# Will this change to a Trainium2 kernel pass its check?

The kernel runs 3 model parts in a row (nemotron, olmoe, olmo) on the 8 cores of one Trainium2 chip. It is written with Tile and Bass and kept as a source tree under src/, which a build step joins into one file. The check builds it, runs it in the instruction-level simulator with the race detector on, and compares the outputs with a reference. The source before the change passes.

## The change

~~~diff
--- a/src/common/arena.py
+++ b/src/common/arena.py
@@ -1,10 +1,12 @@
 from src.common.base import SIZE
+from src.common.stages import ORDER
 KB = 1024
 BANK = 2 * KB
 CONST = (0, 15 * KB)
 SCRATCH = (15 * KB, 8 * KB)
 ACTS = (23 * KB, 36 * KB)
 WEIGHTS = (59 * KB, 148 * KB)
+LENT = (23 * KB + 19200, 32768 - 19200, "MOE_DOWN3")
 def width(shape, dtype):
     n = SIZE[dtype]
     for d in shape[1:]:
@@ -14,7 +16,8 @@
     def __init__(self, tc, sbuf, psum):
         self.tc, self.sbuf, self.psum = tc, sbuf, psum
         self.next_const, self.next_scratch = CONST[0], SCRATCH[0]
-        self.held = [(WEIGHTS[0], WEIGHTS[0] + WEIGHTS[1], -1)]
+        lent, size, stage = LENT
+        self.held = [(lent, lent + size, ORDER[stage]), (WEIGHTS[0], sum(WEIGHTS), -1)]
     def const(self, name, shape, dtype):
         at = self.next_const
         self.next_const += width(shape, dtype)
@@ -31,11 +34,11 @@
     def weight(self, name, shape, dtype, last, done):
         size, best = width(shape, dtype), None
         for i, (start, _, _) in enumerate(self.held):
-            j, free = i, -1
-            while j < len(self.held) and self.held[j][0] < start + size:
-                free = max(free, self.held[j][2])
+            j, end, free = i, start, -1
+            while j < len(self.held) and self.held[j][0] == end < start + size:
+                end, free = self.held[j][1], max(free, self.held[j][2])
                 j += 1
-            if self.held[j - 1][1] >= start + size and (best is None or free < best[0]):
+            if end >= start + size and (best is None or free < best[0]):
                 best = (free, start, i, j)
         free, start, i, j = best
         if free > done:
--- a/src/common/stages.py
+++ b/src/common/stages.py
@@ -3,6 +3,6 @@
 for _e in range(3):
     _NAMES += [f"MOE_GATE{_e + 1}", f"MOE_DOWN{_e}", f"MOE_UP{_e + 1}"]
 _NAMES += ["MOE_DOWN3"]
-_NAMES += ["OLMO_QKV", "OLMO_KEYS", "OLMO_VALUES", "OLMO_O", "OLMO_UP", "OLMO_DOWN"]
+_NAMES += ["OLMO_QKV", *(f"OLMO_{what}{i}" for what in ("KEYS", "VALUES") for i in range(4)), "OLMO_O", "OLMO_UP", "OLMO_DOWN"]
 ORDER = {name: i for i, name in enumerate(_NAMES)}
 
--- a/src/olmo/cache.py
+++ b/src/olmo/cache.py
@@ -7,7 +7,7 @@
 def loads(k, name, last):
     src = k.ins["olmo_" + name].rearrange("b h (s i) e -> (h s) b (i e)", i=BLOCKS)
     for i in range(PIECES):
-        k.stream.add(f"o_{name}{i}", src[:, i * N : (i + 1) * N, :], last)
+        k.stream.add(f"o_{name}{i}", src[:, i * N : (i + 1) * N, :], f"{last}{i}")
 def turn_keys(k, piece):
     nc, t, steps, banks = k.nc, k.stream[f"o_k_past{piece}"], [], [k.arena.bank(f"o_kt{piece}_{n}", [P, 2, BLOCKS * P], BF16, n) for n in range(4)]
     for n, i in enumerate(range(0, N, 2)):
--- a/src/olmo/layer.py
+++ b/src/olmo/layer.py
@@ -4,7 +4,7 @@
 from src.common.matmul import warm
 from src.olmo import attend, cache, final, mlp, oproj, plan, qkv
 from src.olmo.config import B, CHUNKS, HEADS, OWN, ROWS
-BESIDE_ATTENTION = "o_w_up1"
+BESIDE_ATTENTION = "o_w_up0"
 class State:
     pass
 def loads(k):
@@ -38,13 +38,14 @@
     attend.clear(k, s)
     for i in range(cache.PIECES):
         attend.scores(k, s, i)
-    k.stream.fill("OLMO_KEYS", BESIDE_ATTENTION)
+        k.stream.fill(f"OLMO_KEYS{i}", BESIDE_ATTENTION)
     attend.head_norms(k, s)
     attend.turn_scores(k, s)
     attend.softmax(k, s)
     attend.turn_probs(k, s)
     for i in range(cache.PIECES):
         attend.mix(k, s, i)
+        k.stream.fill(f"OLMO_VALUES{i}", BESIDE_ATTENTION)
     attend.send(k, s)
     warm(k, 60, 7)
     oproj.project(k, s)
--- a/src/olmo/plan.py
+++ b/src/olmo/plan.py
@@ -2,6 +2,6 @@
 PROBS, PROBS_BF, PROBS_T, NEW, MIX, PAY, RSTD = 5120, 7168, 8192, 3072, 3456, 3648, 3840
 X2, X2_BF, SILU, HID, SEND = 9216, 12288, 13824, 14592, 15360
 SQUARE2, GAINED, OWN = 16896, 17088, 17472
-MIX_ALL, Y_ALL, RECV, LAST = 23424, 24960, 26624, 28160
-ROWS, OUT = 29696, 19328
+MIX_ALL, Y_ALL, RECV, LAST = 34304, 17664, 5120, 6656
+ROWS, OUT = 13824, 9216
 
~~~

## Review

The diff lends bytes 23 KB + 19200 up to 23 KB + 32768 of the ACTS region to weights after stage MOE_DOWN3, and it rewrites the search in weight. This read opens src/common/arena.py, the first file of the diff: how do act, weight and held place tiles and keep the list ordered?

~~~text
$ cat -n src/common/arena.py | sed -n '1,70p'
1	from src.common.base import SIZE
2	KB = 1024
3	BANK = 2 * KB
4	CONST = (0, 15 * KB)
5	SCRATCH = (15 * KB, 8 * KB)
6	ACTS = (23 * KB, 36 * KB)
7	WEIGHTS = (59 * KB, 148 * KB)
8	def width(shape, dtype):
9	    n = SIZE[dtype]
10	    for d in shape[1:]:
11	        n *= d
12	    return -(-n // 32) * 32
13	class Arena:
14	    def __init__(self, tc, sbuf, psum):
15	        self.tc, self.sbuf, self.psum = tc, sbuf, psum
16	        self.next_const, self.next_scratch = CONST[0], SCRATCH[0]
17	        self.held = [(WEIGHTS[0], WEIGHTS[0] + WEIGHTS[1], -1)]
18	    def const(self, name, shape, dtype):
19	        at = self.next_const
20	        self.next_const += width(shape, dtype)
21	        assert self.next_const <= CONST[0] + CONST[1], name
22	        return self.sbuf.tile(shape, dtype, name=name, offset=at)
23	    def scratch(self, name, shape, dtype):
24	        size = width(shape, dtype)
25	        at = self.next_scratch if self.next_scratch + size <= SCRATCH[0] + SCRATCH[1] else SCRATCH[0]
26	        self.next_scratch = at + size
27	        return self.sbuf.tile(shape, dtype, name=name, offset=at)
28	    def act(self, name, shape, dtype, at):
29	        assert at % 32 == 0 and at + width(shape, dtype) <= ACTS[1], (name, at, width(shape, dtype))
30	        return self.sbuf.tile(shape, dtype, name=name, offset=ACTS[0] + at)
31	    def weight(self, name, shape, dtype, last, done):
32	        size, best = width(shape, dtype), None
33	        for i, (start, _, _) in enumerate(self.held):
34	            j, free = i, -1
35	            while j < len(self.held) and self.held[j][0] < start + size:
36	                free = max(free, self.held[j][2])
37	                j += 1
38	            if self.held[j - 1][1] >= start + size and (best is None or free < best[0]):
39	                best = (free, start, i, j)
40	        free, start, i, j = best
41	        if free > done:
42	            return None
43	        rest = [(start + size, self.held[j - 1][1], self.held[j - 1][2])] if self.held[j - 1][1] > start + size else []
44	        self.held[i:j] = [(start, start + size, last)] + rest
45	        return self.sbuf.tile(shape, dtype, name=name, offset=start)
46	    def bank(self, name, shape, dtype, bank):
47	        assert width(shape, dtype) <= BANK and 0 <= bank < 8, (name, shape)
48	        return self.psum.tile(shape, dtype, name=name, offset=bank * BANK)
~~~

Lines 29-30 place act tiles at 23 KB plus their offset; lines 31-45 keep held sorted, with a remainder taking its own piece's stage. The lent range is therefore ACTS offsets 19200 to 32768, and byte reuse must be ordered. This grep follows the name act: which act tiles are there over the whole of src?

~~~text
$ grep -rnE '\.act\(|act = |ACTS' src
src/nemotron/down.py:13:    send, weights = k.arena.act(f"n_send{j}", [P, 8, T], BF16, plan.SEND[j]), {m: k.stream[f"n_wd{m // 3}"] for m in range(j * 8, j * 8 + 8)}
src/nemotron/output.py:5:    nc, act = k.nc, k.arena.act
src/nemotron/layer.py:31:    act = k.arena.act
src/nemotron/ln.py:7:    s.x = k.arena.act("nx", [TILE, TILES, D], BF16, plan.X)
src/nemotron/ln.py:17:    waste = k.arena.act("n_waste", [TILE, D], BF16, plan.H)
src/nemotron/ln.py:35:        h = k.arena.act(f"nh{step}{part}", [P, b - a, T], BF16, plan.H + (c0 + a) * T * 2)
src/nemotron/up.py:28:        t = k.arena.act(f"n_shift{b}", [P, 2, T], F32, plan.SHIFT + b * 1536)
src/nemotron/up.py:45:        v, hid = k.arena.act(f"n_v{b}", [P, n, T], F32, plan.UP_TEMP[b % 2]), k.arena.act(f"n_hid{b}", [P, n, T], BF16, plan.HID + b * 768)
src/nemotron/attend.py:42:    out = k.arena.act(f"n_mix{h}", [P, T], BF16, plan.MIX[h])
src/nemotron/oproj.py:28:        send, w = k.arena.act(f"n_sendo{j}", [P, 8, T], BF16, plan.SEND_O[j]), k.stream[f"n_wo{j}"]
src/nemotron/oproj.py:37:        m = k.arena.act(f"n_middle{j}", [P, T], F32, plan.MIDDLE + j * 768)
src/nemotron/oproj.py:55:    s.plain, s.square = (k.arena.act(f"n_{n}", [P, OWN, T], F32, at) for n, at in (("plain", plan.PLAIN), ("square", plan.SQUARE)))
src/common/arena.py:6:ACTS = (23 * KB, 36 * KB)
src/common/arena.py:29:        assert at % 32 == 0 and at + width(shape, dtype) <= ACTS[1], (name, at, width(shape, dtype))
src/common/arena.py:30:        return self.sbuf.tile(shape, dtype, name=name, offset=ACTS[0] + at)
src/olmoe/experts.py:25:    g, s.silu = k.arena.act(f"e_g{e}", [P, HID, T], F32, plan.GATE[e % 2]), k.arena.act(f"e_si{e}", [P, HID, T], BF16, plan.SILU[e % 2])
src/olmoe/experts.py:30:    u, hid = k.arena.act(f"e_u{e}", [P, HID, T], F32, plan.UPPED[e % 2]), k.arena.act(f"e_h{e}", [P, HID, T], BF16, plan.HID[e % 2])
src/olmoe/attend.py:14:    s.key = k.arena.act("e_key", [T, T], F32, plan.KEY_ROW)
src/olmoe/combine.py:14:    w, act = [OWN * (t1 - t0) for t0, t1 in PARTS], k.arena.act
src/olmoe/combine.py:22:    ps, y = k.arena.bank(f"e_fold{part}", [P, OWN, t1 - t0], F32, 4 + part), k.arena.act(f"e_yo{part}", [P, OWN, t1 - t0], BF16, plan.Y[part])
src/olmoe/combine.py:29:    nc, act = k.nc, k.arena.act
src/olmoe/qkv.py:23:        g = k.arena.act(f"e_xg{c}", [P, T], BF16, plan.GAINED[j] + c % 8 * 256)
src/olmoe/oproj.py:11:    s.x_own = k.arena.act("e_xown", [P, OWN, T], BF16, plan.X_OWN)
src/olmoe/oproj.py:16:        send, steps = k.arena.act(f"e_sendo{j}", [P, 8, T], BF16, plan.SEND_O[j]), []
src/olmo/final.py:27:    nc, act = k.nc, k.arena.act
src/olmo/mlp.py:21:    si, s.hid = k.arena.act("o_si", [P, UP, B], BF16, plan.SILU), k.arena.act("o_hid", [P, UP, B], BF16, plan.HID)
src/olmo/mlp.py:25:    nc, send = k.nc, k.arena.act("o_send", [P, 8, CHUNKS, ROWS], BF16, plan.SEND)
src/olmo/attend.py:9:    s.prod, s.ps = k.arena.act("o_prod", [P, HEADS, B], F32, plan.PROD), k.arena.bank("o_st", [P, BLOCKS, B, HEADS], F32, 3)
src/olmo/attend.py:15:    nc, st = k.nc, k.arena.act("o_st32", [P, BLOCKS, B], F32, plan.SCORES_T)
src/olmo/attend.py:32:    p = k.arena.act("o_p", [B, HEADS, BLOCKS, HALF], F32, plan.PROBS)
src/olmo/attend.py:33:    s.probs, s.prob_new = k.arena.act("o_pb", [B, BLOCKS, HEADS, HALF], BF16, plan.PROBS_BF), scratch("o_pn", [B, HEADS], BF16)
src/olmo/attend.py:48:    s.pt = k.arena.act("o_pt16", [P, BLOCKS, B, HEADS], BF16, plan.PROBS_T)
src/olmo/attend.py:59:    s.own = k.arena.act("o_new32", [P, HEADS, B], F32, plan.NEW)
src/olmo/attend.py:66:    out = k.arena.act("o_mix16", [P, HEADS, B], BF16, plan.MIX)
~~~

The first read showed that weight takes a stage in last and refuses a place whose stage is above done. This grep follows the diff's calls fill and stream.add: where are they over src, and with which stage?

~~~text
$ grep -rnE '\.fill\(|stream\.add\(|class Stream|def loads|ORDER|\.weight\(' src
src/nemotron/down.py:7:def loads(k, blocks, parts=1):
src/nemotron/down.py:10:        k.stream.add(f"n_wd{b}", src[:, :, b * 3 * P : (b + 1) * 3 * P], "NEM_DOWN", parts)
src/nemotron/layer.py:10:def loads(k):
src/nemotron/layer.py:48:    k.stream.fill("NEM_O", BESIDE_MLP)
src/nemotron/layer.py:50:    k.stream.fill("NEM_UP", BESIDE_MLP)
src/nemotron/up.py:8:def loads(k):
src/nemotron/up.py:11:        k.stream.add(f"n_wup{j}", src[:, j * 8 : j * 8 + 8, :], "NEM_UP")
src/nemotron/attend.py:6:ORDER = (2, 0, 1)
src/nemotron/attend.py:10:    for h in ORDER:
src/nemotron/attend.py:47:    a, b, c = ORDER
src/nemotron/qkv.py:6:def loads(k):
src/nemotron/qkv.py:8:    k.stream.add("n_wk", by_row("w_k"), "NEM_QKV")
src/nemotron/qkv.py:9:    k.stream.add("n_wv", by_row("w_v"), "NEM_QKV")
src/nemotron/qkv.py:11:        k.stream.add(f"n_wq{i}", by_row("w_q")[:, i * 6 : i * 6 + 6, :], "NEM_QKV")
src/nemotron/oproj.py:7:def loads(k):
src/nemotron/oproj.py:10:        k.stream.add(f"n_wo{j}", src[:, :, j * 8 * P : (j + 1) * 8 * P], "NEM_O")
src/schedule.py:29:        k.stream.fill("START", nemotron.BESIDE_ATTENTION)
src/common/stages.py:7:ORDER = {name: i for i, name in enumerate(_NAMES)}
src/common/stream.py:3:from src.common.stages import ORDER
src/common/stream.py:6:class Stream:
src/common/stream.py:11:        self.queue.append((name, src, ORDER[last], parts))
src/common/stream.py:17:            t = self.k.arena.weight(name, list(src.shape), BF16, last, ORDER[done])
src/olmoe/experts.py:6:def loads(k):
src/olmoe/experts.py:11:                k.stream.add(f"e_{n}{e}{i}", rows(n, e)[:, i * 8 : i * 8 + 8, :], f"MOE_{n[2:].upper()}{e}")
src/olmoe/experts.py:14:            k.stream.add(f"e_w_down{e}{b}", rows("w_down", e)[:, :, b * width : (b + 1) * width], f"MOE_DOWN{e}")
src/olmoe/layer.py:10:def loads(k):
src/olmoe/layer.py:35:    k.stream.fill("NEM_DOWN")
src/olmoe/layer.py:43:    k.stream.fill("NEM_DOWN")
src/olmoe/layer.py:45:    k.stream.fill("MOE_QKV")
src/olmoe/layer.py:57:    k.stream.fill("MOE_O")
src/olmoe/layer.py:68:        k.stream.fill(f"MOE_GATE{e}")
src/olmoe/layer.py:73:            k.stream.fill(f"MOE_DOWN{e - 1}")
src/olmoe/layer.py:75:        k.stream.fill(f"MOE_UP{e}")
src/olmoe/layer.py:84:    k.stream.fill(f"MOE_DOWN{EXPERTS - 1}")
src/olmoe/qkv.py:10:def loads(k):
src/olmoe/qkv.py:12:        k.stream.add("e_" + n, k.ins["olmoe_" + n].rearrange("(c p) n -> p c n", p=P), "MOE_QKV")
src/olmoe/oproj.py:8:def loads(k):
src/olmoe/oproj.py:9:    k.stream.add("e_wo", k.ins["olmoe_w_o"].rearrange("(h p) n -> p h n", p=P), "MOE_O")
src/olmo/layer.py:10:def loads(k):
src/olmo/layer.py:34:    k.stream.fill("OLMO_QKV", BESIDE_ATTENTION)
(50 lines in all)
~~~

The second grep showed fill calls in src/olmoe/layer.py with MOE_DOWN3 filled at line 84, and src/common/stream.py using arena.weight at line 17. This read follows that line: when does a load get placed and issued, and on which queue?

~~~text
$ cat -n src/common/stream.py | sed -n '1,45p'
1	from concourse import mybir
2	from src.common.base import BF16
3	from src.common.stages import ORDER
4	SLOTS = 16
5	BEHIND = mybir.DependencyInfo(mybir.DependencyClass.Sync, mybir.DependencyReason.DATA)
6	class Stream:
7	    def __init__(self, k):
8	        self.k, self.queue, self.tiles, self.traced, self.behind = k, [], {}, 0, None
9	        self.ring = [k.tc.alloc_semaphore(f"stream{i}") for i in range(SLOTS)]
10	    def add(self, name, src, last, parts=1):
11	        self.queue.append((name, src, ORDER[last], parts))
12	    def hold(self, event):
13	        self.behind = event
14	    def fill(self, done, stop=None):
15	        while self.traced < len(self.queue) and stop not in self.tiles:
16	            name, src, last, parts = self.queue[self.traced]
17	            t = self.k.arena.weight(name, list(src.shape), BF16, last, ORDER[done])
18	            if t is None:
19	                break
20	            sem = self.ring[self.traced % SLOTS]
21	            with self.k.tc.tile_critical(name=name, done={(sem, 16 * parts): [t]}) as section:
22	                for i in range(parts):
23	                    cut = slice(i * src.shape[2] // parts, (i + 1) * src.shape[2] // parts)
24	                    self.k.nc.sync.dma_start(out=t[:, :, cut], in_=src[:, :, cut]).then_inc(sem, 16)
25	            if self.behind is not None:
26	                self.k.tc.add_manual_dep(section, self.behind.ins.name, BEHIND, reason="the stream is held")
27	                self.behind = None
28	            self.tiles[name] = t
29	            self.traced += 1
30	    def __getitem__(self, name):
31	        return self.tiles[name]
~~~

The stream read goes with the fill at line 84 of src/olmoe/layer.py, where the lent range becomes free. This read follows that line: which code writes or reads ACTS tiles after MOE_DOWN3 is filled, and which tiles are declared there?

~~~text
$ cat -n src/olmoe/layer.py | sed -n '26,98p'
26	    s.rope.make(6)
27	def begin(k, s, x):
28	    s.x = x
29	    warm(k, 30, 7)
30	    qkv.begin(k, s)
31	    qkv.piece(k, s, 0)
32	def run(k, s, before, finish_before, turn_keys, next_sums):
33	    act, const = k.arena.act, k.arena.const
34	    k.stream.hold(before.arrived)
35	    k.stream.fill("NEM_DOWN")
36	    qkv.piece(k, s, 1)
37	    qkv.head_sums(k, s)
38	    k.exchange.end()
39	    s.every2 = const("e_every2", [8, T], F32)
40	    s.recv_o = [act(f"e_recvo{j}", [P, 8, T], BF16, plan.RECV_O[j]) for j in range(OWN)]
41	    s.x2_all = [act(f"e_x2g{j}", [P, 8, T], BF16, plan.X2_ALL[j]) for j in range(OWN)]
42	    k.exchange.begin([*s.recv_o, *s.x2_all, s.every2, before.out_all], 2 + 2 * OWN)
43	    k.stream.fill("NEM_DOWN")
44	    qkv.finish(k, s)
45	    k.stream.fill("MOE_QKV")
46	    attend.scores(k, s)
47	    oproj.residual(k, s)
48	    finish_before()
49	    warm(k, 24, 7)
50	    qkv.head_norms(k, s)
51	    attend.key_row(k, s)
52	    for h in range(HEADS):
53	        attend.softmax(k, s, h)
54	    for h in range(HEADS):
55	        attend.mix(k, s, h)
56	    oproj.project(k, s)
57	    k.stream.fill("MOE_O")
58	    warm(k, 60, 3)
59	    oproj.fold(k, s)
60	    warm(k, 50, 6)
61	    before.send(k)
62	    experts.begin(k, s)
63	    for e in range(EXPERTS):
64	        experts.gate(k, s, e)
65	        if e == 0:
66	            oproj.second_norm(k, s)
67	            k.tables(SILU)
68	        k.stream.fill(f"MOE_GATE{e}")
69	        experts.activate(k, s, e)
70	        if e:
71	            for b in range(4):
72	                experts.down(k, s, e - 1, b)
73	            k.stream.fill(f"MOE_DOWN{e - 1}")
74	        experts.up(k, s, e)
75	        k.stream.fill(f"MOE_UP{e}")
76	    k.tables(EXP_LN)
77	    k.exchange.end()
78	    combine.buffers(k, s)
79	    k.exchange.begin([*s.recv, s.y_all, next_sums], 4)
80	    for b in range(4):
81	        experts.down(k, s, EXPERTS - 1, b)
82	        combine.collect(k, s, 0, b)
83	    combine.scatter(k, s, 0)
84	    k.stream.fill(f"MOE_DOWN{EXPERTS - 1}")
85	    for b in range(4):
86	        combine.collect(k, s, 1, b)
87	    combine.scatter(k, s, 1)
88	    turn_keys(0)
89	    turn_keys(1)
90	    combine.fold(k, s, 0)
91	    turn_keys(2)
92	    turn_keys(3)
93	def finish(k, s):
94	    combine.fold(k, s, 1)
95	    combine.rows(k, s)
~~~

The grep for act named plan offsets such as plan.Y and plan.X_OWN in src/olmoe/combine.py and oproj.py. This read opens src/olmoe/plan.py, which those lines name: which OLMoE offsets fall into 19200 to 32768?

~~~text
$ cat -n src/olmoe/plan.py | sed -n '1,30p'
1	SQUARE, GAINED = (3072, 0), (16224, 26624)
2	QK, TURN_TEMP, QR, V = 12288, 13312, 14336, 15360
3	KEY_ROW, SCORES = 15872, (16384, 16896)
4	PROBS, PROBS_BF, PROBS_T, MIX = (17408, 17920), (18432, 18688), (18944, 2048), (2304, 2560)
5	SEND_O, RECV_O, X2_ALL = (26624, 28672), (30720, 32768), (5120, 7168)
6	X2, PAY, X_OWN = 34816, (35840, 36096), 36352
7	RSTD, GATES = 9216, 9728
8	GATE, SILU, UPPED, HID = (12288, 14336), (16384, 17408), (26624, 28672), (30720, 31744)
9	SEND, RECV = (19328, 20864), (0, 1536)
10	Y = (34304, 34496)
11	Y_ALL = 32768
12	OWN_ROWS, OUT = 4096, 4608
~~~

The grep for act also named src/olmoe/combine.py lines 14 to 29, which use plan.Y after the experts. This read follows those lines: which engine writes and reads the combine tiles, and what follows them?

~~~text
$ cat -n src/olmoe/combine.py | sed -n '1,60p'
1	from src.common.base import ALU, BF16, F32, P
2	from src.common.exchange import GATHER, SCATTER
3	from src.common.matmul import accumulate
4	from src.olmoe import plan
5	from src.olmoe.config import OWN, T
6	NEXT = 48
7	PARTS = ((0, NEXT), (NEXT, T))
8	def collect(k, s, part, bank):
9	    (t0, t1), nc = PARTS[part], k.nc
10	    j, r = bank // 2, bank % 2 * 4
11	    dst = s.send[part][:, r : r + 4, j * (t1 - t0) : (j + 1) * (t1 - t0)]
12	    (nc.scalar.copy if bank % 2 else nc.vector.tensor_copy)(out=dst, in_=s.sums[bank][:, :, t0:t1])
13	def buffers(k, s):
14	    w, act = [OWN * (t1 - t0) for t0, t1 in PARTS], k.arena.act
15	    s.send = [act(f"e_send{n}", [P, 8, w[n]], BF16, plan.SEND[n]) for n in range(2)]
16	    s.recv = [act(f"e_recv{n}", [P, 8, w[n]], BF16, plan.RECV[n]) for n in range(2)]
17	    s.y_all = act("e_yall", [P, 8, w[0]], BF16, plan.Y_ALL)
18	def scatter(k, s, part):
19	    k.exchange.send(s.recv[part][:], s.send[part][:], SCATTER)
20	def fold(k, s, part):
21	    t0, t1 = PARTS[part]
22	    ps, y = k.arena.bank(f"e_fold{part}", [P, OWN, t1 - t0], F32, 4 + part), k.arena.act(f"e_yo{part}", [P, OWN, t1 - t0], BF16, plan.Y[part])
23	    accumulate(k.nc, ps[:].rearrange("p m t -> p (m t)"), [(k.consts.ident[:], s.recv[part][:, r, :]) for r in range(8)])
24	    k.nc.vector.tensor_tensor(out=y[:], in0=ps[:], in1=s.x2[:, :, t0:t1], op=ALU.add)
25	    s.y.append(y)
26	    if part == 0:
27	        s.arrived = k.exchange.send(s.y_all[:], y[:].rearrange("p m t -> p (m t)"), GATHER)
28	def rows(k, s):
29	    nc, act = k.nc, k.arena.act
30	    own, ps = act("e_own16", [P, OWN, T], BF16, plan.OWN_ROWS), k.arena.bank("e_out", [T, OWN, P], BF16, 7)
31	    for y, (t0, t1) in zip(s.y, PARTS):
32	        nc.scalar.copy(out=own[:, :, t0:t1], in_=y[:])
33	    for m in range(OWN):
34	        nc.tensor.transpose(ps[:, m, :], own[:, m, :], k.consts.ident[:])
35	    s.out = act("e_rows", [T, OWN * P], BF16, plan.OUT)
36	    nc.scalar.copy(out=s.out[:], in_=ps[:].rearrange("p m f -> p (m f)"))
37	def send(k, s):
38	    rows = s.out_all[:, :].rearrange("t (j r f) -> r t j f", r=8, j=OWN)
39	    k.exchange.to_first(s.out_all[:, :], lambda r: [(rows[r], s.out[:])])
~~~

The reads showed lent bytes free for line 84's fill, while e_send1, placed at ACTS offset 20864 (plan.py 9), is still written by collect at line 86 and sent at 87. Its release is one hazard; waiting sync DMAs ahead of other sync work is another; moved OLMo plan offsets are a third. This read opens src/olmo/layer.py from the diff: which buffers are declared, and when?

~~~text
$ cat -n src/olmo/layer.py | sed -n '1,75p'
1	from src.common.base import BF16, F32, P
2	from src.common.consts import Vectors, rotation, rows
3	from src.common.kernel import EXP_LN, SILU
4	from src.common.matmul import warm
5	from src.olmo import attend, cache, final, mlp, oproj, plan, qkv
6	from src.olmo.config import B, CHUNKS, HEADS, OWN, ROWS
7	BESIDE_ATTENTION = "o_w_up1"
8	class State:
9	    pass
10	def loads(k):
11	    qkv.loads(k)
12	    cache.loads(k, "k_past", "OLMO_KEYS")
13	    cache.loads(k, "v_past", "OLMO_VALUES")
14	    oproj.loads(k)
15	    mlp.loads(k)
16	def start(k):
17	    s = State()
18	    s.vec = Vectors(k, "o", [(n, rows(k.ins["olmo_" + n])) for n in ("g_qn", "g_kn", "g_a2", "g_m2")])
19	    s.angle_rows = qkv.angles(k)
20	    s.every = k.arena.const("o_every", [8, 2 * B], F32)
21	    s.turn = rotation(k, "o_turn", P // 2)
22	    return s
23	def prepare(k, s):
24	    s.vec.make(6)
25	    qkv.angle_columns(k, s)
26	def run(k, s, x, before, finish_before, store_rows):
27	    act, const = k.arena.act, k.arena.const
28	    s.x = x[:].rearrange("p r (j b) -> p j r b", j=OWN)
29	    s.every2 = const("o_every2", [8, B], F32)
30	    s.mix_all, s.y_all = act("o_mixg", [P, 8, HEADS * B], BF16, plan.MIX_ALL), act("o_yall", [P, 8, OWN * B], BF16, plan.Y_ALL)
31	    qkv.project(k, s)
32	    k.exchange.end()
33	    k.exchange.begin([before.out_all, s.mix_all, s.y_all, s.every2], 4)
34	    k.stream.fill("OLMO_QKV", BESIDE_ATTENTION)
35	    finish_before()
36	    before.send(k)
37	    attend.own_scores(k, s)
38	    attend.clear(k, s)
39	    for i in range(cache.PIECES):
40	        attend.scores(k, s, i)
41	    k.stream.fill("OLMO_KEYS", BESIDE_ATTENTION)
42	    attend.head_norms(k, s)
43	    attend.turn_scores(k, s)
44	    attend.softmax(k, s)
45	    attend.turn_probs(k, s)
46	    for i in range(cache.PIECES):
47	        attend.mix(k, s, i)
48	    attend.send(k, s)
49	    warm(k, 60, 7)
50	    oproj.project(k, s)
51	    warm(k, 60, 7)
52	    k.stream.hold(s.arrived)
53	    k.stream.fill("OLMO_O")
54	    store_rows()
55	    oproj.residual(k, s)
56	    k.exchange.end()
57	    s.recv, s.last = act("o_recv", [P, 8, CHUNKS * ROWS], BF16, plan.RECV), act("o_last", [P, 8, CHUNKS * ROWS], BF16, plan.LAST)
58	    k.exchange.begin([s.recv, s.last], 2)
59	    k.tables(SILU)
60	    mlp.hidden(k, s)
61	    k.tables(EXP_LN)
62	    mlp.down(k, s)
63	    warm(k, 20, 1)
64	    final.finish(k, s)
65	    k.exchange.end()
66	    final.output(k, s)
~~~

Line 30 declares o_mixg, now at 34304, before finish_before at line 35. Offsets 34304 and 34496 are also plan.Y, and 34816 is X2, read by combine.fold. Whether finish_before is the OLMoE finish was not shown. This read follows stream fills to src/schedule.py line 29: in which order do the layers run, and what is passed as finish_before?

~~~text
$ cat -n src/schedule.py | sed -n '1,75p'
1	from src.common.kernel import EXP_LN, Kernel
2	from src.nemotron import down
3	from src.nemotron import layer as nemotron
4	from src.nemotron import output
5	from src.olmo import cache
6	from src.olmo import layer as olmo
7	from src.olmoe import combine, qkv
8	from src.olmoe import layer as olmoe
9	class Before:
10	    def __init__(self, state, send):
11	        self.out_all, self.arrived, self._send, self._state = state.out_all, state.arrived, send, state
12	    def send(self, k):
13	        self._send(k, self._state)
14	def store_rows(k, states):
15	    with k.tc.If(k.nc.sync.partition_id() == 0):
16	        for state, out in zip(states, k.outs):
17	            k.nc.sync.dma_start(out=out[:, :], in_=state.out_all[:, :])
18	def run(tc, ins, outs):
19	    with tc.sbuf_pool(name="plan", bufs=1) as sbuf, tc.psum_pool(name="banks", bufs=1) as psum, tc.manual_schedule():
20	        k = Kernel(tc, ins, outs, sbuf, psum)
21	        nemotron.loads(k)
22	        down.loads(k, range(3), parts=2)
23	        down.loads(k, range(3, 5))
24	        qkv.loads(k)
25	        down.loads(k, range(5, 8))
26	        olmoe.loads(k)
27	        olmo.loads(k)
28	        first = nemotron.start(k)
29	        k.stream.fill("START", nemotron.BESIDE_ATTENTION)
30	        k.tables(EXP_LN)
31	        second, third = olmoe.start(k), olmo.start(k)
32	        nemotron.run(k, first, second.every)
33	        olmoe.prepare(k, second)
34	        olmoe.begin(k, second, first.y_all)
35	        first.out_all = k.nc.dram_tensor("n_rows", outs[0].shape, outs[0].dtype)
36	        olmoe.run(k, second, Before(first, output.send), lambda: nemotron.finish(k, first), lambda piece: cache.turn_keys(k, piece), third.every)
37	        olmo.prepare(k, third)
38	        second.out_all = k.nc.dram_tensor("e_rows_all", outs[1].shape, outs[1].dtype)
39	        olmo.run(k, third, second.y_all, Before(second, combine.send), lambda: olmoe.finish(k, second), lambda: store_rows(k, (first, second)))
40	        assert k.stream.traced == len(k.stream.queue)
~~~

Line 39 passes olmoe.finish as finish_before, so combine.fold part 1 reads e_x2 and declares e_yo1 after o_mixg is declared over their offsets. Line 19's manual schedule raises the question of tile rules. This grep follows the sbuf.tile offset argument in arena.py line 30: where does lib decide overlapping tiles, releases and waits?

~~~text
$ grep -rnE 'overlap|[Mm]anual_schedule|last (use|access|reader)|released? (tile|slot|memory|when|after)|after (its )?release|[Dd]eadlock' lib/concourse/tile.py
(library or docs, not printed)
~~~

The grep in lib/concourse/tile.py did not show the rule for a tile declared over a live one. This grep follows those words through docs: what is said of tiles at a fixed offset that overlap and of when the older one ends?

~~~text
$ grep -rnE 'offset=|overlap.*(tile|slot)|(tile|slot).*overlap|released? (by|when|after|at)|older tile|earlier tile|last (use|access|reader)' docs
(library or docs, not printed)
~~~

Line 48 of docs/trainium-docs/programming-models/02-tile.md says overlapping offset tiles get waits, at a tile's first write, on tiles written earlier. Fold's write of e_yo1 follows exchange.begin on o_mixg in program order. This read opens src/common/exchange.py, imported by combine.py line 2: what does begin do with its buffers?

~~~text
$ cat -n src/common/exchange.py | sed -n '1,80p'
1	from concourse.mybir import EngineType
2	from concourse.replica_groups import get_cc_xor_peer_info
3	from src.common.base import CORES
4	GROUP = [list(range(CORES))]
5	GATHER = "R p c -> S p R c"
6	GATHER_SUMS = "R p c -> S (R p) c"
7	SCATTER = "R p S c -> S p R c"
8	class Exchange:
9	    def __init__(self, k):
10	        self.k, self.tc, self.guard, self.round, self.free = k, k.tc, None, None, []
11	    def begin(self, tiles, sends):
12	        self.guard = self.tc.collective(replica_groups=GROUP, shared_outs=[t[tuple(slice(None) for _ in t.shape)] for t in tiles], sems=sends)
13	        self.round = self.guard.__enter__()
14	        self.free = list(self.round.sems)
15	    def end(self):
16	        self.guard.__exit__(None, None, None)
17	    def send(self, into, source, pattern):
18	        sem = self.free.pop(0)
19	        how = {"rearrange": pattern} if pattern == SCATTER else {"repeat": pattern}
20	        return self.round.wait_inc(sem, self.round.remote_dma_broadcast_einops(into, source, remote_sem=sem, **how), acquire=[into])
21	    def to_first(self, whole, parts):
22	        sem = self.free.pop(0)
23	        for arm in self.tc.SwitchCoreId([EngineType.Pool]):
24	            rank = arm.logical % CORES
25	            peers = [get_cc_xor_peer_info(arm.logical - rank + r, r, node_id_4=int(arm) // 128) for r in range(CORES)]
26	            for into, source in parts(rank):
27	                if rank:
28	                    to = peers[rank]
29	                    self.round.remote_dma(into, source, remote_sem=sem, pid=to.peer_pid, routing_id=to.peer_routing_id, dma_engine_mask=to.peer_dma_mask)
30	                else:
31	                    self.k.nc.gpsimd.dma_start(out=into, in_=source)
32	            if not rank:
33	                self.round.wait_inc(sem, len(parts(0)) * sum(p.peer_dma_mask.bit_count() for p in peers[1:]), acquire=[whole])
~~~

Exchange.begin passes its buffers as shared_outs to tc.collective (exchange.py 12) and remote sends follow; that its entry claims the bytes as a write is likely, not shown. So o_mixg is likely claimed before fold writes e_yo1 at 34496. Separately, line 84 can place a weight over e_send1 before line 86 first writes e_send1. Weight sizes were not read. Question: does the check find a cycle of waits?

## Verdict

1. The change lends ACTS offsets 19200 to 32768 to the weight stream from MOE_DOWN3, adds finer fills, and moves OLMo buffers; o_mixg goes to 34304. 2. Before, WEIGHTS and ACTS were disjoint, and o_mixg lay at 23424. The Tile page says that a tile's first write waits for tiles written earlier on its bytes. 3. e_send1 lies at 20864. src/olmoe/layer.py 84 fills with MOE_DOWN3, while collect first writes e_send1 at 86 and scatter sends it at 87. A weight DMA traced at 84 over those bytes is the earlier tile, so collect must wait for its OLMo readers, which need the OLMoE result. This fires if an OLMo weight is placed over e_send1 at line 84; sizes were not read, so placement is likely. 4. o_mixg is passed to exchange.begin at src/olmo/layer.py 33; finish_before at 35 runs combine.fold part 1, which reads e_x2 at 34816 and first writes e_yo1 at 34496. If begin's shared_outs count as a write, likely, e_yo1 waits for o_mixg's users, which come later. This is a second cycle. 5. Open: the new search in weight keeps adjacent pieces together and looks sound from the diff; the moves of RECV, LAST, ROWS and OUT, and sync loads ahead of store_rows, were not traced to their last readers. 6. Both main risks are waits on later users, not unordered accesses, because Tile adds the waits. Step 3 weighs most: deadlock.

Forecast: deadlock.

## The check

~~~text
tile_stack_nemotron_olmoe_olmo.py: 41 modules, 1477 lines
E   concourse.bass_interp.DeadlockException: Deadlock detected!
E   Tile o_kt0_0_4599 (needed by I-7583, InstRemoteWaitInc from src/common/pipeline.py:8) is waiting for a slot of tag 'offset=0 bytes=2048 bufs=1 align_bytes=32' of pool 'banks' (bufs=1); all of that tag's slots are held by e_y0_3580.
E   Tile e_send1_4490 (needed by I-4594, InstTensorCopy from src/olmoe/combine.py:12) is waiting for a slot of tag 'offset=44416 bytes=2560 bufs=1 align_bytes=32' of pool 'plan' (bufs=1); live tiles on the bytes of that tag's free slots: o_v_past3_4578.
E   Tile o_w_gate1_5033 (needed by I-7637, InstRemoteWaitInc from src/common/stream.py:21) is waiting for a slot of tag 'offset=72704 bytes=16384 bufs=1 align_bytes=32' of pool 'plan' (bufs=1); live tiles on the bytes of that tag's free slots: o_w_k_4003, o_w_q_3926.
E   If the tiles on a line above must be live at the same time, raise bufs= for their tag or give some of them another tag.
E   If tiles on the same bytes must be live at the same time, give one of them other bytes, for example with offset= or a larger ring window.
Core 0 deadlocked waiting for tile slot o_kt0_0_4599 (space=PSUM, bytes=262144, tag=Some("offset=0 bytes=2048 bufs=1 align_bytes=32_banks_98")) in I-7583
Core 0 deadlocked waiting for tile slot e_send1_4490 (space=SB, bytes=327680, tag=Some("offset=44416 bytes=2560 bufs=1 align_bytes=32_plan_95")) in I-4594
Core 0 deadlocked waiting for tile slot e_send1_4490 (space=SB, bytes=327680, tag=Some("offset=44416 bytes=2560 bufs=1 align_bytes=32_plan_95")) in I-4593
Core 0 deadlocked waiting for tile slot o_w_gate1_5033 (space=SB, bytes=2097152, tag=Some("offset=72704 bytes=16384 bufs=1 align_bytes=32_plan_95")) in I-7637
(cores stuck: [0]; every core's waits and its program are in check.log)
1 failed
~~~

## Finding the cause

The check found a cycle at the build: e_send1 waits for its slot, whose bytes are held by o_v_past3. The forecast's first cycle is confirmed; the message names neither o_mixg nor e_yo1. This grep follows o_v_past3 to the sizes: what are the OLMo and OLMoE constants B, N and T?

~~~text
$ grep -rnE '^[A-Z_, ]+ = ' src
src/nemotron/config.py:2:T, D, HIDDEN = 192, 3072, 9216
src/nemotron/config.py:3:TILE, TILES = 96, 2
src/nemotron/config.py:4:CHUNKS = D // 128
src/nemotron/config.py:5:GROUP = 3
src/nemotron/config.py:6:OWN = 3
src/nemotron/config.py:7:UP = HIDDEN // 8 // 128
src/nemotron/config.py:8:EPS = 1e-5
src/nemotron/config.py:9:SCALE = 0.088388348
src/nemotron/layer.py:7:BESIDE_ATTENTION, BESIDE_MLP = "n_wd2", "e_w_up01"
src/nemotron/plan.py:1:X, H = 0, 12288
src/nemotron/plan.py:2:QK, QR, TURN_TEMP, V = 21504, 23040, 24576, 26112
src/nemotron/plan.py:3:PROBS = (12288, 13824, 15360)
src/nemotron/plan.py:4:PROBS_BF = (16896, 17664, 18432)
src/nemotron/plan.py:5:PROBS_T = (19200, 19840, 20480)
src/nemotron/plan.py:6:MIX = (21504, 21888, 22272)
src/nemotron/plan.py:7:SEND_O = (12288, 15360, 18432)
src/nemotron/plan.py:8:RECV_O = (0, 3072, 6144)
src/nemotron/plan.py:10:PLAIN, SQUARE, MIDDLE = 21504, 12768, 24320
src/nemotron/plan.py:12:SHIFT, HID, UP_TEMP = 0, 12768, (16224, 17760)
src/nemotron/plan.py:13:SEND = (26624, 29696, 32768)
src/nemotron/plan.py:14:RECV = RECV_O
src/nemotron/plan.py:15:Y_ALL = 19328
src/nemotron/plan.py:16:Y, OUT = 23424, 24576
src/nemotron/ln.py:5:STEP, OF_ACT = 5, 2
src/nemotron/up.py:7:PAIRS = -(-UP // 2)
src/nemotron/attend.py:6:ORDER = (2, 0, 1)
src/common/stages.py:1:_NAMES = ["START", "NEM_QKV", "NEM_O", "NEM_UP", "NEM_DOWN", "MOE_QKV", "MOE_O"]
src/common/stages.py:7:ORDER = {name: i for i, name in enumerate(_NAMES)}
src/common/base.py:4:SIZE = {BF16: 2, F32: 4}
src/common/base.py:5:ALU = mybir.AluOpType
src/common/base.py:6:ACT = mybir.ActivationFunctionType
src/common/base.py:7:AXIS = mybir.AxisListType
src/common/base.py:8:CORES = 8
src/common/base.py:9:P = 128
src/common/base.py:10:ALL = ("core_a", "core_b", "hbm")
src/common/arena.py:3:KB = 1024
src/common/arena.py:4:BANK = 2 * KB
src/common/arena.py:5:CONST = (0, 15 * KB)
src/common/arena.py:6:SCRATCH = (15 * KB, 8 * KB)
src/common/arena.py:7:ACTS = (23 * KB, 36 * KB)
(96 lines in all)
~~~

This grep follows the names in the message through the output of the last check: which instructions and tiles does check.log show for o_v_past3, o_mixg and e_yo1, and does any line tie o_mixg to a wait?

~~~text
$ grep -rnE 'Tile .*waiting|^ *o_mixg|e_yo1.*wait|o_mixg.*wait|o_v_past[0-3].*held|needed by' check.log
11437:E   Tile o_kt0_0_4599 (needed by I-7583, InstRemoteWaitInc from src/common/pipeline.py:8) is waiting for a slot of tag 'offset=0 bytes=2048 bufs=1 align_bytes=32' of pool 'banks' (bufs=1); all of that tag's slots are held by e_y0_3580.
11438:E   Tile e_send1_4490 (needed by I-4594, InstTensorCopy from src/olmoe/combine.py:12) is waiting for a slot of tag 'offset=44416 bytes=2560 bufs=1 align_bytes=32' of pool 'plan' (bufs=1); live tiles on the bytes of that tag's free slots: o_v_past3_4578.
11439:E   Tile o_w_gate1_5033 (needed by I-7637, InstRemoteWaitInc from src/common/stream.py:21) is waiting for a slot of tag 'offset=72704 bytes=16384 bufs=1 align_bytes=32' of pool 'plan' (bufs=1); live tiles on the bytes of that tag's free slots: o_w_k_4003, o_w_q_3926.
~~~

o_v_past3 comes from src/olmo/cache.py, changed by the diff, and its size decides which part of the lent range is free of e_send1. This read asks what shape each cache piece has.

~~~text
$ cat -n src/olmo/cache.py | sed -n '1,30p'
1	from src.common.base import BF16, P
2	from src.common.pipeline import copy
3	from src.olmo.config import B
4	PIECES = 4
5	N = B // PIECES
6	BLOCKS = 4
7	def loads(k, name, last):
8	    src = k.ins["olmo_" + name].rearrange("b h (s i) e -> (h s) b (i e)", i=BLOCKS)
9	    for i in range(PIECES):
10	        k.stream.add(f"o_{name}{i}", src[:, i * N : (i + 1) * N, :], f"{last}{i}")
11	def turn_keys(k, piece):
12	    nc, t, steps, banks = k.nc, k.stream[f"o_k_past{piece}"], [], [k.arena.bank(f"o_kt{piece}_{n}", [P, 2, BLOCKS * P], BF16, n) for n in range(4)]
13	    for n, i in enumerate(range(0, N, 2)):
14	        ps, engine = banks[n % 4], nc.scalar if n % 2 else nc.vector
15	        cols = [(j, slice(block * P, (block + 1) * P)) for j in range(2) for block in range(BLOCKS)]
16	        turns = [dict(out=ps[:, j, c], lhsT=t[:, i + j, c], rhs=k.consts.ident[:], start=True, stop=True, is_transpose=True) for j, c in cols]
17	        steps.append((ps, turns, engine, lambda i=i, ps=ps, put=copy(engine): put(out=t[:, i : i + 2, :], in_=ps[:])))
18	    k.pipeline.run(steps, [t, k.consts.ident])
19	def block(k, name, b, i):
20	    return k.stream[f"o_{name}{b // N}"][:, b % N, i * P : (i + 1) * P]
21	def sequences(piece):
22	    return range(piece * N, (piece + 1) * N)
~~~

The log adds no line on o_mixg or e_yo1. Piece size is N times 512 elements (cache.py 5 and 8, if e is 128), but N needs B, which the cut list did not show. This grep in src/olmo, where cache.py imports B, asks for B, HEADS and the plan offsets.

~~~text
$ grep -rnE '^[A-Z0-9_, ]+ = ' src/olmo
src/olmo/config.py:2:B, D, HIDDEN = 48, 2048, 8192
src/olmo/config.py:3:CHUNKS = D // 128
src/olmo/config.py:4:HEADS = 2
src/olmo/config.py:5:OWN = 2
src/olmo/config.py:6:UP = HIDDEN // 8 // 128
src/olmo/config.py:7:ROWS = B // 8
src/olmo/config.py:8:EPS = 1e-6
src/olmo/config.py:9:SCALE = 0.088388348
src/olmo/layer.py:7:BESIDE_ATTENTION = "o_w_up0"
src/olmo/mlp.py:6:HALVES = 2
src/olmo/plan.py:1:QK, TURN_TEMP, QR, V, PROD, SCORES_T = 0, 384, 1152, 1536, 1920, 2304
src/olmo/plan.py:2:PROBS, PROBS_BF, PROBS_T, NEW, MIX, PAY, RSTD = 5120, 7168, 8192, 3072, 3456, 3648, 3840
src/olmo/plan.py:3:X2, X2_BF, SILU, HID, SEND = 9216, 12288, 13824, 14592, 15360
src/olmo/plan.py:4:SQUARE2, GAINED, OWN = 16896, 17088, 17472
src/olmo/plan.py:5:MIX_ALL, Y_ALL, RECV, LAST = 34304, 17664, 5120, 6656
src/olmo/plan.py:6:ROWS, OUT = 13824, 9216
src/olmo/cache.py:4:PIECES = 4
src/olmo/cache.py:5:N = B // PIECES
src/olmo/cache.py:6:BLOCKS = 4
src/olmo/attend.py:7:HALF = P // HEADS
~~~

The list of constants was cut before src/olmoe, whose T and OWN give the end of e_send1. This grep asks for those values, so that the bytes at 20864 and the first byte above e_send1 can be worked out.

~~~text
$ grep -rnE '^[A-Z0-9_, ]+ = ' src/olmoe
src/olmoe/experts.py:5:BLOCKS = (4, 4, 1, 1)
src/olmoe/config.py:2:T, D, HIDDEN = 128, 2048, 512
src/olmoe/config.py:3:CHUNKS = D // 128
src/olmoe/config.py:4:HEADS = 2
src/olmoe/config.py:5:OWN = 2
src/olmoe/config.py:6:EXPERTS = 4
src/olmoe/config.py:7:HID = HIDDEN // 128
src/olmoe/config.py:8:EPS = 1e-5
src/olmoe/config.py:9:SCALE = 0.088388348
src/olmoe/plan.py:1:SQUARE, GAINED = (3072, 0), (16224, 26624)
src/olmoe/plan.py:2:QK, TURN_TEMP, QR, V = 12288, 13312, 14336, 15360
src/olmoe/plan.py:3:KEY_ROW, SCORES = 15872, (16384, 16896)
src/olmoe/plan.py:4:PROBS, PROBS_BF, PROBS_T, MIX = (17408, 17920), (18432, 18688), (18944, 2048), (2304, 2560)
src/olmoe/plan.py:5:SEND_O, RECV_O, X2_ALL = (26624, 28672), (30720, 32768), (5120, 7168)
src/olmoe/plan.py:6:X2, PAY, X_OWN = 34816, (35840, 36096), 36352
src/olmoe/plan.py:7:RSTD, GATES = 9216, 9728
src/olmoe/plan.py:8:GATE, SILU, UPPED, HID = (12288, 14336), (16384, 17408), (26624, 28672), (30720, 31744)
src/olmoe/plan.py:9:SEND, RECV = (19328, 20864), (0, 1536)
src/olmoe/plan.py:10:Y = (34304, 34496)
src/olmoe/plan.py:11:Y_ALL = 32768
src/olmoe/plan.py:12:OWN_ROWS, OUT = 4096, 4608
src/olmoe/combine.py:6:NEXT = 48
src/olmoe/combine.py:7:PARTS = ((0, NEXT), (NEXT, T))
src/olmoe/qkv.py:8:PIECES = 2
src/olmoe/qkv.py:9:LAST = CHUNKS - 1
~~~

The forecast left open whether a collective's shared_outs take a tile's slot at entry. This grep follows shared_outs from exchange.py 12 into lib/concourse/tile.py: which lines say what the entry does with these buffers, as e_yo1 at 34496 lies inside o_mixg?

~~~text
$ grep -rnE shared_outs lib/concourse/tile.py
(library or docs, not printed)
~~~

B is 48, so N is 12 and a piece is 12 * 512 * 2 = 12288 bytes: it needs the lent range from 19200 to 31488. e_send1 is 8 * 160 * 2 = 2560 bytes at 20864 to 23424. The shared_outs grep named their checks and arguments, not their slots, so e_yo1 inside o_mixg stays open. Does moving e_send1 clear the deadlock, and does the rest hold?

The message says that e_send1, needed by the copy at src/olmoe/combine.py 12, waits for offset 44416, held by o_v_past3. 44416 is 23552 + 20864, plan.SEND[1]. LENT in src/common/arena.py frees ACTS offsets 19200 to 32768 for MOE_DOWN3, and src/olmoe/layer.py 84 fills with that stage. o_v_past3 has 12288 bytes, likely at 19200 to 31488, so its DMA is traced over 20864 to 23424 before collect at line 86 first writes e_send1. The copy waits for o_v_past3's release, whose readers come with OLMo attention. That is traced behind the copy, and its input y_all is gathered by combine.fold part 0 at line 90, also behind it. The LENT entry set it off. e_send1 belongs outside the lent range; GATE's bytes 12288 to 16384 (two e_g tiles of 4 * 128 * 4 = 2048) are declared before line 78 and named in no combine tile.

~~~diff
--- a/src/olmoe/plan.py
+++ b/src/olmoe/plan.py
@@ -6,7 +6,7 @@
 X2, PAY, X_OWN = 34816, (35840, 36096), 36352
 RSTD, GATES = 9216, 9728
 GATE, SILU, UPPED, HID = (12288, 14336), (16384, 17408), (26624, 28672), (30720, 31744)
-SEND, RECV = (19328, 20864), (0, 1536)
+SEND, RECV = (19328, 12288), (0, 1536)
 Y = (34304, 34496)
 Y_ALL = 32768
 OWN_ROWS, OUT = 4096, 4608
~~~

The cycle of e_send1 and o_v_past3 should vanish, since e_send1 at 12288 to 14848 lies below the lent range. The kernel likely passes; if it fails, the likely cause is e_yo1 at 34496 inside o_mixg at 34304 to 35840.

~~~text
tile_stack_nemotron_olmoe_olmo.py: 41 modules, 1477 lines
E   concourse.bass_interp.DeadlockException: Deadlock detected!
E   Tile o_w_up0_5690 (needed by I-7649, InstRemoteWaitInc from src/common/stream.py:21) is waiting for a slot of tag 'offset=175104 bytes=16384 bufs=1 align_bytes=32' of pool 'plan' (bufs=1); live tiles on the bytes of that tag's free slots: o_k_past0_4081.
E   Tile o_mixg_4908 (needed by I-5031, InstRemoteDMABroadcastHostgenTriggerAnt from src/common/exchange.py:13) is waiting for a slot of tag 'offset=57856 bytes=1536 bufs=1 align_bytes=32' of pool 'plan' (bufs=1); live tiles on the bytes of that tag's free slots: e_x2_2399.
E   If tiles on the same bytes must be live at the same time, give one of them other bytes, for example with offset= or a larger ring window.
Core 0 deadlocked waiting for tile slot o_w_up0_5690 (space=SB, bytes=2097152, tag=Some("offset=175104 bytes=16384 bufs=1 align_bytes=32_plan_95")) in I-7649
Core 0 deadlocked waiting for tile slot o_mixg_4908 (space=SB, bytes=196608, tag=Some("offset=57856 bytes=1536 bufs=1 align_bytes=32_plan_95")) in I-5031
(cores stuck: [0]; every core's waits and its program are in check.log)
1 failed
~~~

e_send1 no longer waits; now o_mixg waits on e_x2. A new place for its 1536 bytes is best kept clear of OLMoE's tail and of OLMo tiles used before exchange.end at line 56. This grep follows the plan names in src/olmo: which tiles use SILU, HID, SEND, X2, ROWS and OWN?

~~~text
$ grep -rnE 'plan\.[A-Z]' src/olmo
src/olmo/layer.py:30:    s.mix_all, s.y_all = act("o_mixg", [P, 8, HEADS * B], BF16, plan.MIX_ALL), act("o_yall", [P, 8, OWN * B], BF16, plan.Y_ALL)
src/olmo/layer.py:58:    s.recv, s.last = act("o_recv", [P, 8, CHUNKS * ROWS], BF16, plan.RECV), act("o_last", [P, 8, CHUNKS * ROWS], BF16, plan.LAST)
src/olmo/final.py:13:    square = act("o_y2f", [P, CHUNKS * ROWS], BF16, plan.SQUARE2)
src/olmo/final.py:15:    gained = act("o_yg", wide, F32, plan.GAINED)
src/olmo/final.py:23:    s.y = act("o_yo", wide, BF16, plan.OWN)
src/olmo/final.py:28:    rows, out = act("o_rows", [P, CHUNKS, B], BF16, plan.ROWS), act("o_out", [B, CHUNKS, P], BF16, plan.OUT)
src/olmo/mlp.py:21:    si, s.hid = k.arena.act("o_si", [P, UP, B], BF16, plan.SILU), k.arena.act("o_hid", [P, UP, B], BF16, plan.HID)
src/olmo/mlp.py:25:    nc, send = k.nc, k.arena.act("o_send", [P, 8, CHUNKS, ROWS], BF16, plan.SEND)
src/olmo/attend.py:9:    s.prod, s.ps = k.arena.act("o_prod", [P, HEADS, B], F32, plan.PROD), k.arena.bank("o_st", [P, BLOCKS, B, HEADS], F32, 3)
src/olmo/attend.py:15:    nc, st = k.nc, k.arena.act("o_st32", [P, BLOCKS, B], F32, plan.SCORES_T)
src/olmo/attend.py:32:    p = k.arena.act("o_p", [B, HEADS, BLOCKS, HALF], F32, plan.PROBS)
src/olmo/attend.py:33:    s.probs, s.prob_new = k.arena.act("o_pb", [B, BLOCKS, HEADS, HALF], BF16, plan.PROBS_BF), scratch("o_pn", [B, HEADS], BF16)
src/olmo/attend.py:48:    s.pt = k.arena.act("o_pt16", [P, BLOCKS, B, HEADS], BF16, plan.PROBS_T)
src/olmo/attend.py:59:    s.own = k.arena.act("o_new32", [P, HEADS, B], F32, plan.NEW)
src/olmo/attend.py:66:    out = k.arena.act("o_mix16", [P, HEADS, B], BF16, plan.MIX)
src/olmo/qkv.py:28:    square, raw = const("o_sq", [P, 2 * HEADS, B], BF16), act("o_qk", [P, 2 * HEADS, B], BF16, plan.QK)
src/olmo/qkv.py:29:    temp, s.q = act("o_temp", [P, 2 * HEADS, B], F32, plan.TURN_TEMP), act("o_q", [P, 2 * HEADS, B], BF16, plan.QR)
src/olmo/qkv.py:34:    s.v = act("o_v", [P, HEADS, B], F32, plan.V)
src/olmo/oproj.py:14:    pay, square = act("o_pay", [P, OWN, B], BF16, plan.PAY), const("o_y2", [P, OWN, B], BF16)
src/olmo/oproj.py:29:    rstd = act("o_rstdrow", [P, B], F32, plan.RSTD)
src/olmo/oproj.py:31:    s.x2, s.x2_bf = act("o_x2", [P, CHUNKS, B], F32, plan.X2), act("o_x2b", [P, CHUNKS, B], BF16, plan.X2_BF)
~~~

SILU, HID and SEND lie in mlp.py 21 and 25, reached from layer.py 60 and 62, and ROWS in final.py 28, all after exchange.end at line 56. o_x2 ends at 12288 and o_x2b at 13824; SQUARE2 starts at 16896. So 14848 to 16384 meets no earlier OLMo tile in the printed list. Does o_mixg there clear the cycle?

The message says that o_mixg, needed by the collective's entry at src/common/exchange.py 13, waits for offset 57856, with e_x2 live there. 57856 is 23552 + 34304, the MIX_ALL that the change set in src/olmo/plan.py; its 1536 bytes reach 35840. e_x2 starts at 34816, and e_yo1 at 34496. src/olmo/layer.py enters the collective at line 33, so the tile is claimed there, but combine.fold part 1, which reads e_x2 and writes e_yo1, comes with finish_before at line 35. The collective's entry waits for e_x2's release, and the fold is traced behind the entry; e_yo1 would likely wait for o_mixg in turn. Offsets 14848 to 16384 lie above the moved e_send1 (12288 to 14848), below the lent range and outside the tail's tiles.

~~~diff
--- a/src/olmo/plan.py
+++ b/src/olmo/plan.py
@@ -2,6 +2,6 @@
 PROBS, PROBS_BF, PROBS_T, NEW, MIX, PAY, RSTD = 5120, 7168, 8192, 3072, 3456, 3648, 3840
 X2, X2_BF, SILU, HID, SEND = 9216, 12288, 13824, 14592, 15360
 SQUARE2, GAINED, OWN = 16896, 17088, 17472
-MIX_ALL, Y_ALL, RECV, LAST = 34304, 17664, 5120, 6656
+MIX_ALL, Y_ALL, RECV, LAST = 14848, 17664, 5120, 6656
 ROWS, OUT = 13824, 9216
 
~~~

The wait of o_mixg for e_x2 should vanish, and the wait of o_w_up0 for o_k_past0 likely with it, as that load is behind the stuck OLMo steps. The kernel likely passes, with the lent range and the finer fills unchanged.

~~~text
tile_stack_nemotron_olmoe_olmo.py: 41 modules, 1477 lines
Relative error of output 0 in the simulator: 5.372e-03
Relative error of output 1 in the simulator: 6.168e-03
Relative error of output 2 in the simulator: 7.955e-03
1 passed
~~~

The fix was run again with one part left out at a time (lines of the changed kernel):
- src/olmo/plan.py:5: needed; without it: E   concourse.bass_interp.DeadlockException: Deadlock detected!
- src/olmoe/plan.py:9: needed; without it: E   concourse.bass_interp.DeadlockException: Deadlock detected!

## Why

The change deadlocks at the build through two overlaps. LENT in src/common/arena.py lets the fill at src/olmoe/layer.py 84 place o_v_past3 over e_send1, which collect first writes at line 86; the first check names this pair, and o_v_past3's readers come later, in OLMo attention. MIX_ALL at 34304 puts o_mixg over e_x2 and e_yo1: the collective entered at src/olmo/layer.py 33 waits for e_x2, which the fold in finish_before at 35 still reads, and that same instruction first writes e_yo1, which likely waits for o_mixg in turn; the second check names o_mixg and e_x2. Leaving out either move brings a deadlock back. Whether e_yo1 would block alone is not isolated.

The first try slipped by moving only e_send1, while o_mixg still covered e_x2.

In these runs the build deadlocked while either named pair shared bytes, with one tile claimed before lines that still used the other, and passed when both pairs had separate bytes.

Read before the verdict: src/common/arena.py:1-70, src/common/stream.py:1-45, src/olmoe/layer.py:26-98, src/olmoe/plan.py:1-30, src/olmoe/combine.py:1-60, src/olmo/layer.py:1-75, src/schedule.py:1-75, src/common/exchange.py:1-80.
